# Will this change to a Trainium2 kernel pass its check?

The kernel runs 3 model parts in a row (gemma1b, dsv2, olmo1) on the 8 cores of one Trainium2 chip. It is written with Tile and Bass and kept as a source tree under src/, which a build step joins into one file. The check builds it, runs it in the instruction-level simulator with the race detector on, and compares the outputs with a reference. The source before the change passes.

## The change

~~~diff
--- a/src/common/exchange.py
+++ b/src/common/exchange.py
@@ -2,7 +2,7 @@
 from concourse.libnrt import get_dma_mask_from_physical, logical_to_physical_core_id, PhysicalAddress
 CHIP = [list(range(8))]
 class Round:
-    OPEN = 3
+    OPEN = 5
     def __init__(self, tc, into):
         self.tc, self.into, self.open = tc, into, []
     def __enter__(self):
--- a/src/dsv2/attn_out.py
+++ b/src/dsv2/attn_out.py
@@ -7,9 +7,9 @@
     a, z = (FIRST, OWN) if second else (0, FIRST)
     t = z - a
     parts, n = ((m.sums0, m.sums1), SPLIT) if second else ((m.sumsx,), TILES)
-    sq, out, root = (m.sqb, m.h2b, m.rsb) if second else (m.sqa, m.h2a, m.rsa)
-    banks, total = ((b[7], b[5]), b[6]) if second else ((b[0],), b[1])
-    uses = [*parts, m.x1, sq, root, out, m.y0a, c.ident, c.ones, c.gain, c.eps, total, *banks] + [m.hall2a, m.ha] * second
+    sq, outs, root = (m.sqb, (m.h2b0, m.h2b1), m.rsb) if second else (m.sqa, (m.h2a,), m.rsa)
+    banks, total = ((b[2], b[4]), b[5]) if second else ((b[0],), b[1])
+    uses = [*parts, m.x1, sq, root, *outs, m.y0a, c.ident, c.ones, c.gain, c.eps, total, *banks] + [m.hall2a, m.ha] * second
     with lanes.section("dsv2.attn_out", uses) as s:
         pe, act, dve = s.pe, s.act, s.dve
         s.warm()
@@ -28,8 +28,7 @@
             squared.append(act.up(norms.squares(nc, sq[:, tiles, :], m.x1[:, tiles, a:z])))
             nc.vector.wait_ge(dve.sem, x1)
             gains = norms.over_tokens(gain(c, "dsv2_g_m")[:, tiles], t)
-            sent = dve.up(nc.vector.tensor_tensor(out[:, tiles, :], m.x1[:, tiles, a:z], gains, ALU.mult))
-        s.free(dve, sent, out)
+            s.free(dve, dve.up(nc.vector.tensor_tensor(outs[i][:], m.x1[:, tiles, a:z], gains, ALU.mult)), outs[i])
         if second:
             s.free(dve, ffn_pack(nc, s, m), m.ha)
         for k in range(TILES):
--- a/src/dsv2/ffn.py
+++ b/src/dsv2/ffn.py
@@ -59,10 +59,9 @@
 def pack(nc, s, m):
     return s.dve.up(nc.vector.tensor_copy(m.ha[:].rearrange("p n (c t) -> p c n t", c=8), m.hall2a[:]))
 def pack_more(env, m):
-    for half, out in enumerate((m.hb0, m.hb1)):
-        with env.lanes.section("dsv2.pack_more", [m.hall2b, out]) as s:
-            tiles = slice(SPLIT * half, SPLIT * half + SPLIT)
-            s.dve.up(env.nc.vector.tensor_copy(out[:].rearrange("p n (c t) -> p c n t", c=8), m.hall2b[:, :, tiles, :]))
+    for arrived, out in ((m.hall2b0, m.hb0), (m.hall2b1, m.hb1)):
+        with env.lanes.section("dsv2.pack_more", [arrived, out]) as s:
+            s.dve.up(env.nc.vector.tensor_copy(out[:].rearrange("p n (c t) -> p c n t", c=8), arrived[:]))
 def lift_piece(env, m, first, last, split=0):
     nc, banks = env.nc, env.banks[:6] if split else env.banks[5 : 5 + min(3, last - first)]
     with env.lanes.section("dsv2.lift", [m.hb0, m.hb1, m.gate0, m.gate1, m.up0, m.up1, m.rootsb, m.act, m.hidb, *banks]) as s:
--- a/src/dsv2/plan.py
+++ b/src/dsv2/plan.py
@@ -46,13 +46,15 @@
     "sums1": (A + 27712, [128, 8, 8, 26], BF16),
     "x1": (A + 32480, [128, 16, 32], F32),
     "h2a": (A + 16352, [128, 16, 6], BF16),
-    "h2b": (A + 16544, [128, 16, 26], BF16),
+    "h2b0": (A + 16544, [128, 8, 26], BF16),
+    "h2b1": (A + 16960, [128, 8, 26], BF16),
     "rsa": (A + 13280, [128, 6], F32),
     "rsb": (A + 13312, [128, 26], F32),
     "rootsa": (CONST + 6112, [128, 8, 6], F32),
     "rootsb": (CONST + 2592, [128, 8, 26], F32),
     "hall2a": (A + 3328, [128, 8, 16, 6], BF16),
-    "hall2b": (A + 4864, [128, 8, 16, 26], BF16),
+    "hall2b0": (A + 4864, [128, 8, 8, 26], BF16),
+    "hall2b1": (A + 8192, [128, 8, 8, 26], BF16),
     "ha": (A + 17504, [128, 16, 48], BF16),
     "hb0": (A + 37088, [128, 8, 208], BF16),
     "hb1": (A + 40416, [128, 8, 208], BF16),
--- a/src/gemma1b/plan.py
+++ b/src/gemma1b/plan.py
@@ -65,7 +65,7 @@
     "partb": (A, [128, 8, 9, 16], BF16),
     "sumsa0": (A + 20544, [128, 8, 5, 32], BF16),
     "sumsa1": (A + 23104, [128, 8, 4, 32], BF16),
-    "sumsb": (A + 49792, [128, 8, 9, 16], BF16),
+    "sumsb": (W + 140800, [128, 8, 9, 16], BF16),
     "fold": (A + 11520, [128, 9, 32], F32),
     "fsq": (A + 12672, [128, 9, 32], BF16),
     "nat": (A + 20736, [128, 1152], BF16),
--- a/src/schedule.py
+++ b/src/schedule.py
@@ -112,7 +112,6 @@
         stream.gate()
         stream.batch(lifts[0])
         g_ffn.lift_waiting(env, g, 0, 1, 2)
-        warm.section(env, env.banks[7], 4)
         g_fold.start(env, g, 0)
         g_fold.start(env, g, 1)
         g_fold.finish(env, g, False, d.y0a)
@@ -140,7 +139,8 @@
     d_scores.run(env, d, g_ffn.lower_waiting(env, g))
 def dsv2_out(env, d, g, o):
     stream = env.stream
-    with Round(env.tc, [d.sumsx[:], d.sums0[:], d.sums1[:], d.hall2a[:], d.hall2b[:], g.sumsb[:], d.rootsa[:], d.rootsb[:]]) as r:
+    into = [d.sumsx[:], d.sums0[:], d.sums1[:], d.hall2a[:], d.hall2b0[:], d.hall2b1[:], d.rootsa[:], d.rootsb[:], g.sumsb[:]]
+    with Round(env.tc, into) as r:
         d_mix.start(env, d)
         r.scatter(0, d.partx[:])
         d_mix.products(env, d, 0)
@@ -150,12 +150,13 @@
         d_attn_out.run(env, d, False)
         r.gather(3, d.h2a[:])
         r.gather(6, d.rsa[:], "R p t -> S p R t")
+        d_attn_out.run(env, d, True)
+        r.gather(4, d.h2b0[:])
+        r.gather(5, d.h2b1[:])
+        r.gather(7, d.rsb[:], "R p t -> S p R t")
+        stream.sent(env.lanes)
         g_ffn.leave_lower(env, g)
-        r.scatter(5, g.partb[:])
-        d_attn_out.run(env, d, True)
-        r.gather(4, d.h2b[:])
-        r.gather(7, d.rsb[:], "R p t -> S p R t")
-        stream.sent(env.lanes)
+        r.scatter(8, g.partb[:])
         env.nc.scalar.preload_act_table_set(SILU)
         d_ffn.lift(env, d)
 def dsv2_ffn(env, d, g, o):
@@ -164,16 +165,9 @@
     stream.batch(*d_layer.lower_loads(env, d))
     more = o_layer.loads(env, o)
     stream.run((more["k"][:2], more["k"][2:]))
-    env.nc.scalar.preload_act_table_set(LOG_EXP)
-    warm.section(env, env.banks[7], 6)
-    g_fold.start(env, g)
     d_ffn.pack_more(env, d)
-    g_fold.finish(env, g, True, env.c.y0t)
-    env.nc.scalar.preload_act_table_set(SILU)
-    warm.section(env, env.banks[6], 4)
     d_ffn.lift_piece(env, d, 0, 3, split=SPLIT)
     d_ffn.lower(env, d)
-    g_output.rows(env, g)
 def settle(env, *last):
     env.nc.sync.clobber_nop([env.nc.sync.lower_ap(t[:]) for t in last])
 def tail(env, g, d, o, outs):
@@ -186,8 +180,7 @@
         env.stream.gate()
         more = o_layer.loads(env, o)
         env.stream.run((more["qkv"][:1], more["qkv"][1:]))
-        g_output.own(env, g, y0)
-        r.to_rank0(6, g.nat[:48, :], g_output.place(y0))
+        g_fold.start(env, g)
         d_ffn.lift_piece(env, d, 3, 6)
         nc.scalar.preload_act_table_set(LOG_EXP)
         d_fold.first(env, d)
@@ -200,8 +193,12 @@
         env.stream.run((more["v"][:2], more["v"][2:], more["wo"]))
         r.scatter(5, d.y1t[:, :, 0:6].rearrange("p (s n) t -> p s n t", s=8))
         o_scores.prepare(env, o)
+        g_fold.finish(env, g, True, env.c.y0t)
         for chunk in range(4):
             o_cache.run(env, o, chunk)
+        g_output.rows(env, g)
+        g_output.own(env, g, y0)
+        r.to_rank0(6, g.nat[:48, :], g_output.place(y0))
         d_ffn.lower_piece(env, d, 0, 4)
         o_token.run(env, o)
         d_ffn.lower_piece(env, d, 4, 9)
@@ -219,10 +216,10 @@
         r.to_rank0(7, d.nat0[:32, :], g_output.place(y1[0]))
         on_rank0(tc, lambda: d_output.store(env, y1, 0, outs[1]))
         d_fold.second(env, d, 1)
+        o_output.project(env, o)
+        r.to_rank0(9, o.y[:48, :], o_output.place(o.rows))
         d_output.rows(env, d, 1, outs[1], g_output.place)
         r.to_rank0(8, d.nat1[:32, :], g_output.place(y1[1]))
-        o_output.project(env, o)
-        r.to_rank0(9, o.y[:48, :], o_output.place(o.rows))
         o_output.store_own(env, o, outs[2])
         settle(env, d.sumsa, d.down, o.hall, o.mix, d.nat0, d.sumsb0, d.sumsb1, o.pt, o.p, o.new, o.st, o.s, o.hp, o.t, o.inv, o.vt, o.qr, o.prod,
                d.hidb, d.partb0, d.partb1, o.k0, o.k1, o.k2, o.k3, o.v0, o.v1, o.v2, o.v3, o.wq, o.wk, o.wv, *env.banks[:6])
~~~

## Review

The diff raises Round.OPEN from 3 to 5 and moves exchanges, folds and tile addresses. What follows in the second part of src/schedule.py, where the last fold, the outputs and the to_rank0 sends are moved?

~~~text
$ cat -n src/schedule.py | sed -n '160,239p'
160	        d_ffn.lift(env, d)
161	def dsv2_ffn(env, d, g, o):
162	    stream = env.stream
163	    stream.gate()
164	    stream.batch(*d_layer.lower_loads(env, d))
165	    more = o_layer.loads(env, o)
166	    stream.run((more["k"][:2], more["k"][2:]))
167	    env.nc.scalar.preload_act_table_set(LOG_EXP)
168	    warm.section(env, env.banks[7], 6)
169	    g_fold.start(env, g)
170	    d_ffn.pack_more(env, d)
171	    g_fold.finish(env, g, True, env.c.y0t)
172	    env.nc.scalar.preload_act_table_set(SILU)
173	    warm.section(env, env.banks[6], 4)
174	    d_ffn.lift_piece(env, d, 0, 3, split=SPLIT)
175	    d_ffn.lower(env, d)
176	    g_output.rows(env, g)
177	def settle(env, *last):
178	    env.nc.sync.clobber_nop([env.nc.sync.lower_ap(t[:]) for t in last])
179	def tail(env, g, d, o, outs):
180	    nc, tc = env.nc, env.tc
181	    y0, y1 = g_output.buffer(env), d_output.buffers(env)
182	    into = [d.sumsa[:], o.hall[:], o.mixall[:], d.sumsb0[:], d.sumsb1[:], o.res[:], y0[:], y1[0][:], y1[1][:], o.rows[:], o.roots[:]]
183	    with Round(tc, into) as r:
184	        r.scatter(0, d.parta[:])
185	        env.stream.sent(env.lanes)
186	        env.stream.gate()
187	        more = o_layer.loads(env, o)
188	        env.stream.run((more["qkv"][:1], more["qkv"][1:]))
189	        g_output.own(env, g, y0)
190	        r.to_rank0(6, g.nat[:48, :], g_output.place(y0))
191	        d_ffn.lift_piece(env, d, 3, 6)
192	        nc.scalar.preload_act_table_set(LOG_EXP)
193	        d_fold.first(env, d)
194	        o_entry.start(env, o, d.y1t)
195	        r.gather(1, o.h[:])
196	        o_entry.finish(env, o)
197	        r.gather(10, o.rs[:], "R p t -> S p R t")
198	        env.stream.sent(env.lanes)
199	        env.stream.gate()
200	        env.stream.run((more["v"][:2], more["v"][2:], more["wo"]))
201	        r.scatter(5, d.y1t[:, :, 0:6].rearrange("p (s n) t -> p s n t", s=8))
202	        o_scores.prepare(env, o)
203	        for chunk in range(4):
204	            o_cache.run(env, o, chunk)
205	        d_ffn.lower_piece(env, d, 0, 4)
206	        o_token.run(env, o)
207	        d_ffn.lower_piece(env, d, 4, 9)
208	        r.scatter(3, d.partb0[:])
209	        d_ffn.lower_piece(env, d, 9, 14, o_scores.products(env, o, each=4))
210	        o_scores.weights(env, o)
211	        d_ffn.lower_piece(env, d, 14, 16)
212	        r.scatter(4, d.partb1[:])
213	        o_scores.flip(env, o)
214	        o_mix.run(env, o)
215	        r.gather(2, o.mix[:])
216	        on_rank0(tc, lambda: g_output.store(env, y0, outs[0], after=r.last_send()))
217	        d_fold.second(env, d, 0)
218	        d_output.rows(env, d, 0, outs[1], g_output.place)
219	        r.to_rank0(7, d.nat0[:32, :], g_output.place(y1[0]))
220	        on_rank0(tc, lambda: d_output.store(env, y1, 0, outs[1]))
221	        d_fold.second(env, d, 1)
222	        d_output.rows(env, d, 1, outs[1], g_output.place)
223	        r.to_rank0(8, d.nat1[:32, :], g_output.place(y1[1]))
224	        o_output.project(env, o)
225	        r.to_rank0(9, o.y[:48, :], o_output.place(o.rows))
226	        o_output.store_own(env, o, outs[2])
227	        settle(env, d.sumsa, d.down, o.hall, o.mix, d.nat0, d.sumsb0, d.sumsb1, o.pt, o.p, o.new, o.st, o.s, o.hp, o.t, o.inv, o.vt, o.qr, o.prod,
228	               d.hidb, d.partb0, d.partb1, o.k0, o.k1, o.k2, o.k3, o.v0, o.v1, o.v2, o.v3, o.wq, o.wk, o.wv, *env.banks[:6])
229	        on_rank0(tc, lambda: (d_output.store(env, y1, 1, outs[1]), o_output.store(env, o, outs[2])))
230	        settle(env, d.nat1, d.y1t, o.y, o.yt, o.mixall, o.res, o.wo0, o.wo1, *env.banks[6:])
~~~

The diff moves a tile in src/gemma1b/plan.py and splits tiles in src/dsv2/plan.py. Which byte offsets and sizes do the tiles of src/gemma1b/plan.py have, and who lies at W + 140800, the new place of sumsb?

~~~text
$ cat -n src/gemma1b/plan.py | sed -n '1,80p'
1	from src.common.arena import BF16, CONST, F32, WEIGHT as W, WORK as A
2	TABLE = {
3	    "wk0": (W, [128, 4, 256], BF16),
4	    "wk1": (W + 2048, [128, 5, 256], BF16),
5	    "wv": (W + 4608, [128, 9, 256], BF16),
6	    "wq": (W + 9216, [128, 9, 256], BF16),
7	    "wo": (W + 13824, [128, 2, 1152], BF16),
8	    "gate": (W + 22080, [128, 9, 864], BF16),
9	    "up0": (W + 37632, [128, 4, 864], BF16),
10	    "up1": (W + 44544, [128, 5, 864], BF16),
11	    "down": (W + 53184, [128, 7, 1152], BF16),
12	    "xo": (A, [128, 1152], BF16),
13	    "xt": (A + 2304, [128, 9, 48], F32),
14	    "sq": (A + 4032, [128, 9, 48], BF16),
15	    "xg": (A + 4896, [128, 9, 48], F32),
16	    "rs": (A + 49600, [128, 48], F32),
17	    "kprod": (A + 6624, [128, 4, 48], F32),
18	    "ksq": (A + 7392, [128, 2, 48], BF16),
19	    "krs": (A + 7584, [128, 48], F32),
20	    "kvo": (A + 7776, [128, 4, 48], BF16),
21	    "kvall": (A + 8160, [128, 8, 4, 48], BF16),
22	    "xgo": (A + 11232, [128, 9, 48], BF16),
23	    "xq": (W + 69312, [128, 2, 1152], BF16),
24	    "sqq": (W + 73920, [128, 9, 192], BF16),
25	    "xgq": (A + 20544, [128, 9, 192], BF16),
26	    "vt": (A + 47008, [128, 2, 384], BF16),
27	    "v": (A + 43168, [128, 3, 256], BF16),
28	    "qprod": (A + 15168, [128, 4, 192], F32),
29	    "qsq": (A + 18240, [128, 2, 192], BF16),
30	    "rq": (A + 19008, [128, 2], F32),
31	    "rs2": (A + 19072, [128, 48], F32),
32	    "pause": (W + 79744, [128, 1024], BF16),
33	    "qt": (A + 19776, [128, 2, 192], BF16),
34	    "sm": (A + 20544, [128, 2, 384], F32),
35	    "p": (A + 23616, [128, 2, 384], BF16),
36	    "qraw": (A + 25920, [128, 2, 192], F32),
37	    "kraw": (A + 27456, [128, 2, 48], F32),
38	    "pt": (A + 28224, [128, 3, 192], BF16),
39	    "st": (A + 29376, [128, 16], F32),
40	    "mix": (A + 29440, [128, 2, 192], BF16),
41	    "yhead0": (A + 15168, [128, 8, 5, 24], BF16),
42	    "yhead1": (A + 17088, [128, 8, 4, 24], BF16),
43	    "ysums0": (A + 49792, [128, 8, 5, 24], BF16),
44	    "ysums1": (A + 51712, [128, 8, 4, 24], BF16),
45	    "t": (A + 30208, [128, 9, 48], F32),
46	    "h2": (A + 31936, [128, 9, 32], BF16),
47	    "h2c": (A + 32512, [128, 9, 16], BF16),
48	    "x1": (A + 45280, [128, 9, 32], F32),
49	    "x1b": (CONST + 1920, [128, 9, 16], F32),
50	    "hall": (A + 32800, [128, 8, 9, 32], BF16),
51	    "hallc": (A + 37408, [128, 8, 9, 16], BF16),
52	    "roots": (A + 13280, [128, 8, 32], F32),
53	    "rootsc": (A + 14304, [128, 8, 16], F32),
54	    "eps2": (CONST + 2496, [128, 48], BF16),
55	    "root": (A + 14816, [128, 32], F32),
56	    "rootc": (A + 14944, [128, 16], F32),
57	    "xtg": (A + 20544, [128, 9, 48], F32),
58	    "ygg": (A + 22272, [128, 9, 48], F32),
59	    "gg": (A + 24000, [128, 9], F32),
60	    "act": (A, [128, 3, 256], F32),
61	    "hida": (A + 3072, [128, 7, 256], BF16),
62	    "hidb": (A + 52096, [128, 7, 128], BF16),
63	    "parta0": (A + 6912, [128, 8, 5, 32], BF16),
64	    "parta1": (A + 9472, [128, 8, 4, 32], BF16),
65	    "partb": (A, [128, 8, 9, 16], BF16),
66	    "sumsa0": (A + 20544, [128, 8, 5, 32], BF16),
67	    "sumsa1": (A + 23104, [128, 8, 4, 32], BF16),
68	    "sumsb": (A + 49792, [128, 8, 9, 16], BF16),
69	    "fold": (A + 11520, [128, 9, 32], F32),
70	    "fsq": (A + 12672, [128, 9, 32], BF16),
71	    "nat": (A + 20736, [128, 1152], BF16),
72	}
~~~

Tile sumsb spans 8 x 9 x 16 x 2 = 2304 bytes, from W + 140800 to W + 143104. Which files make up src/, so that the other plan can be opened?

~~~text
$ wc -l src/*
     1 src/NAME
   206 src/build.py
    22 src/common/arena.py
    37 src/common/consts.py
    11 src/common/env.py
    50 src/common/exchange.py
   134 src/common/ffn.py
    17 src/common/leave.py
    17 src/common/norms.py
   108 src/common/order.py
   123 src/common/setup.py
    25 src/common/softmax.py
    48 src/common/stream.py
    14 src/common/tables.py
     9 src/common/warm.py
    41 src/dsv2/attn_out.py
     9 src/dsv2/config.py
    77 src/dsv2/ffn.py
    16 src/dsv2/fold.py
    37 src/dsv2/keys.py
    49 src/dsv2/latent.py
    39 src/dsv2/layer.py
    42 src/dsv2/mix.py
    14 src/dsv2/output.py
    71 src/dsv2/plan.py
    44 src/dsv2/queries.py
    31 src/dsv2/scores.py
    50 src/gemma1b/attn_out.py
    12 src/gemma1b/config.py
    51 src/gemma1b/entry.py
    57 src/gemma1b/ffn.py
    37 src/gemma1b/fold.py
    29 src/gemma1b/heads.py
    42 src/gemma1b/keys.py
    14 src/gemma1b/layer.py
    20 src/gemma1b/mix.py
    19 src/gemma1b/output.py
    72 src/gemma1b/plan.py
    27 src/gemma1b/queries.py
    30 src/gemma1b/scores.py
    17 src/main.py
    25 src/olmo1/cache.py
    10 src/olmo1/config.py
    25 src/olmo1/entry.py
    13 src/olmo1/layer.py
    27 src/olmo1/mix.py
    25 src/olmo1/output.py
    37 src/olmo1/plan.py
    61 src/olmo1/scores.py
    34 src/olmo1/token.py
   230 src/schedule.py
  2256 total
~~~

Which tiles of src/olmo1/plan.py lie in A + 11520 to A + 13248 and in W + 140800 to W + 143104?

~~~text
$ cat -n src/olmo1/plan.py | sed -n '1,37p'
1	from src.common.arena import BF16, CONST, F32, WEIGHT as W, WORK as A
2	TABLE = {
3	    **{f"k{i}": (W + 71424 + 6144 * i, [128, 24, 128], BF16) for i in range(4)},
4	    **{f"v{i}": (W + 46848 + 6144 * i, [128, 24, 128], BF16) for i in range(4)},
5	    "wq": (W + 96000, [128, 16, 256], BF16),
6	    "wk": (W + 104192, [128, 16, 256], BF16),
7	    "wv": (W + 138752, [128, 16, 256], BF16),
8	    "wo0": (W + 112384, [128, 8, 256], BF16),
9	    "wo1": (W + 146944, [128, 8, 256], BF16),
10	    "mean": (A + 3264, [128, 6], F32),
11	    "cen": (A + 2496, [128, 16, 6], F32),
12	    "sq": (A + 20320, [128, 16, 6], BF16),
13	    "rs": (A + 20704, [128, 6], F32),
14	    "roots": (CONST + 6304, [128, 8, 6], F32),
15	    "h": (A + 20512, [128, 16, 6], BF16),
16	    "hall": (A + 13280, [128, 8, 16, 6], BF16),
17	    "hp": (A + 17504, [128, 16, 48], BF16),
18	    "qk": (A + 14816, [128, 192], BF16),
19	    "turned": (A + 15200, [128, 192], F32),
20	    "qr": (A + 15968, [128, 192], BF16),
21	    "vt": (A + 16352, [128, 96], F32),
22	    "prod": (A + 16736, [128, 96], F32),
23	    "s": (A + 17120, [128, 96], F32),
24	    "st": (A + 17504, [128, 16], F32),
25	    "p": (A + 17568, [128, 128], BF16),
26	    "inv": (A + 17824, [128, 96], F32),
27	    "ps": (A + 11520, [128, 128], BF16),
28	    "pt": (A + 11776, [128, 2, 96], BF16),
29	    "new": (A + 18528, [128, 128], F32),
30	    "t": (A + 19040, [128, 96], F32),
31	    "mix": (A + 19424, [128, 2, 48], BF16),
32	    "mixall": (A + 52256, [128, 8, 2, 48], BF16),
33	    "res": (A + 30400, [128, 8, 2, 6], BF16),
34	    "yt": (A + 30592, [128, 96], BF16),
35	    "rows": (A + 7424, [128, 1792], BF16),
36	    "y": (A + 31296, [128, 256], BF16),
37	}
~~~

The moved tail work runs g_fold.start before d_ffn.lift_piece and g_fold.finish before o_cache.run. Which tiles, banks and engines does src/gemma1b/fold.py use in start and finish?

~~~text
$ cat -n src/gemma1b/fold.py | sed -n '1,37p'
1	from src.common import ffn, norms
2	from src.common.consts import ALU, gain
3	from src.gemma1b.config import FIRST, OWN, SPLIT, TILES
4	PARTS = ((0, SPLIT), (SPLIT, TILES))
5	def _view(m, second):
6	    a, z = (FIRST, OWN) if second else (0, FIRST)
7	    return z - a, m.fsq[:, :, : z - a], m.fold[:, :, : z - a]
8	def start(env, m, part=None):
9	    nc, c, second = env.nc, env.c, part is None
10	    t, sq, yg = _view(m, second)
11	    (a, z), sums, bank = ((0, TILES), m.sumsb, env.banks[7]) if second else (PARTS[part], (m.sumsa0, m.sumsa1)[part], env.banks[7 - part])
12	    with env.lanes.section("gemma.fold", [sums, m.fold, m.fsq, c.ident, c.gain, bank]) as s:
13	        s.warm()
14	        full = ffn.fold(nc, s.pe, c.ident, bank[:, : (z - a) * t], lambda r: sums[:, r, :, :])
15	        y = bank[:, : (z - a) * t].rearrange("p (n t) -> p n t", n=z - a)
16	        nc.scalar.wait_ge(s.pe.sem, full)
17	        got = s.act.up(norms.squares(nc, sq[:, a:z, :], y))
18	        s.free(s.act, got, m.fsq)
19	        nc.vector.wait_ge(s.act.sem, got)
20	        s.dve.up(nc.vector.tensor_tensor(yg[:, a:z, :], y, norms.over_tokens(gain(c, "gemma1b_g_m2")[:, a:z], t), ALU.mult))
21	def finish(env, m, second, out):
22	    nc, c, bank = env.nc, env.c, env.banks[6 if second else 5]
23	    t, sq, yg = _view(m, second)
24	    x1 = m.x1b if second else m.x1
25	    eps2 = m.eps2[:, FIRST:] if second else m.eps2[:, :FIRST]
26	    with env.lanes.section("gemma.folded", [m.fold, m.fsq, m.rs2, m.eps2, x1, out, c.ident, c.ones, bank]) as s:
27	        s.warm()
28	        nc.tensor.matmul(bank[:, :t], c.ident[:, :], eps2, start=True, stop=False)
29	        for k in range(TILES):
30	            last = nc.tensor.matmul(bank[:, :t], c.ones[:, :], sq[:, k, :], start=False, stop=k == TILES - 1)
31	        root = norms.root(nc, s, m.rs2[:, :t], bank[:, :t], 0.0, (s.pe, s.pe.up(last)))
32	        nc.vector.wait_ge(s.act.sem, root)
33	        scaled = s.dve.up(nc.vector.tensor_tensor(yg, yg, norms.over_tiles(m.rs2[:, :t], TILES), ALU.mult))
34	        nc.vector.wait_ge(s.dve.sem, scaled)
35	        dst = out[:, :, FIRST:] if out is c.y0t else out[:]
36	        s.free(s.dve, s.dve.up(nc.vector.tensor_tensor(dst, yg, x1[:], ALU.add)), out)
37	        s.tick(s.dve)
~~~

The olmo1 plan puts wv at W + 138752 with 16 x 256 x 2 = 8192 bytes, to W + 146944, which contains all of the new sumsb. Does the qkv load that tail runs at line 188, now ahead of the moved g_fold.start, write wv?

~~~text
$ cat -n src/olmo1/layer.py | sed -n '1,13p'
1	from src.olmo1.config import CHUNK
2	def loads(env, m):
3	    rows = lambda name: env.ins["olmo1_" + name].rearrange("(k p) n -> p k n", p=128)
4	    cache = lambda name: env.ins["olmo1_" + name].rearrange("b h (s j) e -> (h s) b (j e)", j=2)
5	    wide = lambda t: t[:].rearrange("p (b x) e -> p b (x e)", x=2)
6	    chunks = lambda cached, tensors: [(t, cached[:, CHUNK // 2 * i : CHUNK // 2 * (i + 1), :], wide(t)) for i, t in enumerate(tensors)]
7	    wo = rows("w_o")
8	    return {
9	        "k": chunks(cache("k_past"), (m.k0, m.k1, m.k2, m.k3)),
10	        "qkv": [(m.wq, rows("w_q")), (m.wk, rows("w_k")), (m.wv, rows("w_v"))],
11	        "v": chunks(cache("v_past"), (m.v0, m.v1, m.v2, m.v3)),
12	        "wo": [(m.wo0, wo[:, 0:8, :]), (m.wo1, wo[:, 8:16, :])],
13	    }
~~~

Yes: layer.py line 10 with schedule.py line 188 loads wv before the moved fold. What do the docs say of overlapping tensors placed at fixed offsets, and of reading a tensor whose bytes another has taken?

~~~text
$ grep -rnE 'overlap|alias|alloc_sbuf_tensor_at|uninit|clobber|stale' docs
(library or docs, not printed)
~~~

The docs search pointed to 02-tile.md, lines 154 to 160. Does Tile order the later fold after the wv load?

~~~text
$ cat -n docs/trainium-docs/programming-models/02-tile.md | sed -n '135,175p'
(library or docs, not printed)
~~~

02-tile.md line 154 says that, outside a section's body and at its edges, Tile orders accesses to tensors which alloc_sbuf_tensor_at put on shared bytes under different names as it orders overlapping accesses to one tensor. Which lines in lib/concourse tie a read of SBUF to the tensor that owns or last wrote those bytes?

~~~text
$ grep -rnE 'another tensor|other tensor|different tensor|last writ(er|ten by)|wrong tensor|now holds|tensor_owner|(never|not) (been )?written|recycled' lib/concourse
(library or docs, not printed)
~~~

The lib search pointed to bass_interp_rust.pyi line 462 on reads of another tensor's bytes. Which banks hold the products of lower_waiting until leave_lower in src/gemma1b/ffn.py, now that attn_out runs between them?

~~~text
$ cat -n src/gemma1b/ffn.py | sed -n '1,57p'
1	from src.common import ffn
2	from src.common.consts import ACT
3	from src.gemma1b.config import FIRST, HIDDEN_TILES, LATE, OWN, SPLIT, TILES
4	TILES_ROWS = [(i, rows) for i, (_, rows) in enumerate(HIDDEN_TILES)]
5	AT = [at for at, _ in HIDDEN_TILES]
6	ROWS = [rows for _, rows in HIDDEN_TILES]
7	MORE = 8 * (OWN - FIRST)
8	WAIT = {0: (0, 1), 1: (2, 3), 2: (4, 5), 4: (6,)}
9	LOWER_WAIT = (6, 7)
10	def _weights(m):
11	    gate = lambda i, k: m.gate[:, k, AT[i] : AT[i] + ROWS[i]]
12	    return gate, lambda i, k: m.up0[:, k, AT[i] : AT[i] + ROWS[i]] if k < LATE else m.up1[:, k - LATE, AT[i] : AT[i] + ROWS[i]]
13	def _lift(nc, s, m, banks, tiles, hid, moving, columns, root):
14	    return ffn.lift(
15	        nc, s, banks, tiles, TILES, *_weights(m), moving,
16	        ACT.Gelu_apprx_tanh, lambda i: m.act[:, i, :], lambda i: hid[: ROWS[i], i, :], columns, root=root,
17	    )
18	def _down(m):
19	    return lambda n, k: m.down[: ROWS[k], k, 128 * n : 128 * n + 128]
20	def _lower(nc, s, m, banks, outs, hid, out, ready, columns, halves=None, between=None):
21	    ffn.lower(
22	        nc, s, banks, outs, len(ROWS), _down(m),
23	        lambda k: hid[: ROWS[k], k, :], ready,
24	        out, columns, lambda bank: bank.rearrange("p (c t) -> p c t", c=8), halves, between,
25	    )
26	def first(env, m, more, late):
27	    nc, b = env.nc, env.banks
28	    uses = [m.hall, m.roots, m.gate, m.up0, m.up1, m.down, m.act, m.hida, m.parta0, m.parta1, *b[:7]]
29	    uses += {id(t): t for t in more}.values()
30	    with env.lanes.section("gemma.ffn", uses) as s:
31	        s.warm()
32	        ready = _lift(nc, s, m, b[0:3], TILES_ROWS, m.hida, lambda k: m.hall[:, :, k, :], 8 * FIRST, m.roots[:])
33	        out = ffn.in_halves(SPLIT, m.parta0, m.parta1)
34	        _lower(nc, s, m, b[3:7], range(TILES), m.hida, out, ready, 8 * FIRST, (SPLIT, m.parta0, m.parta1), lambda i: late(s, i))
35	def lift_waiting(env, m, *tiles):
36	    place = {i: (env.banks[b], 2 * MORE * j) for b, group in WAIT.items() for j, i in enumerate(group)}
37	    banks = {id(place[i][0]): place[i][0] for i in tiles}.values()
38	    with env.lanes.section("gemma.lift", [m.hallc, m.gate, m.up0, m.up1, *banks]) as s:
39	        ffn.lift_waiting(env.nc, s, tiles, TILES, *_weights(m), lambda k: m.hallc[:, :, k, :], place.get, MORE)
40	def leave_waiting(env, m):
41	    groups = [(env.banks[b], tiles, ROWS[tiles[-1]]) for b, tiles in WAIT.items()]
42	    with env.lanes.section("gemma.leave", [m.act, m.hidb, m.rootsc, *(bank for bank, _, _ in groups)]) as s:
43	        ffn.leave_waiting(env.nc, s, groups, MORE, ACT.Gelu_apprx_tanh, m.act, lambda tiles: m.hidb[:, tiles[0] : tiles[-1] + 1, :], m.rootsc[:])
44	def lower_waiting(env, m):
45	    banks = [env.banks[i] for i in LOWER_WAIT]
46	    work = lambda s: ffn.lower_waiting(env.nc, s, range(len(banks) * 4), len(ROWS), _down(m), lambda k: m.hidb[: ROWS[k], k, :], lambda n: (banks[n // 4], MORE * (n % 4)), MORE)
47	    return (m.hidb, m.down, *banks), work
48	def leave_lower(env, m):
49	    nc, banks = env.nc, [env.banks[i] for i in LOWER_WAIT]
50	    first = 4 * len(banks)
51	    with env.lanes.section("gemma.leave", [m.hidb, m.down, m.partb, *banks, env.banks[3]]) as s:
52	        wide = lambda bank, n: bank[:, : MORE * n].rearrange("p (n c t) -> p c n t", n=n, c=8)
53	        s.act.up(nc.scalar.copy(m.partb[:, :, 0:4, :], wide(banks[0], 4)))
54	        s.dve.up(nc.vector.tensor_copy(m.partb[:, :, 4:8, :], wide(banks[1], 4)))
55	        last = ffn.lower_waiting(nc, s, range(first, TILES), len(ROWS), _down(m), lambda k: m.hidb[: ROWS[k], k, :], lambda n: (env.banks[3], MORE * (n - first)), MORE)
56	        nc.scalar.wait_ge(s.pe.sem, last)
57	        s.act.up(nc.scalar.copy(m.partb[:, :, first:, :], wide(env.banks[3], TILES - first)))
~~~

Is the check on reads active by default, and does it raise for bytes of another tensor?

~~~text
$ cat -n lib/concourse/bass_interp_rust.pyi | sed -n '452,475p'
(library or docs, not printed)
~~~

leave_lower uses banks 6, 7 and 3 and the second run of attn_out now 2, 4 and 5, so they are disjoint; the stub confirms that reading another tensor's bytes raises by default. g.fold spans A + 11520 to A + 12672 and stays live until the moved g_fold.finish, while o.ps lies at A + 11520 and o.pt at A + 11776. Does o_scores.prepare, which runs between start and finish, write either of them?

~~~text
$ cat -n src/olmo1/scores.py | sed -n '1,61p'
1	from concourse import mybir
2	from src.common.arena import half
3	from src.common.consts import ACT, ALU
4	from src.olmo1.config import CHUNK, HALF, PAIRS, SCALE, SEQS, cached
5	def products(env, m, each=3):
6	    nc, c, b = env.nc, env.c, env.banks
7	    keys = (m.k0, m.k1, m.k2, m.k3)
8	    def steps(s):
9	        for _ in range(12):
10	            yield
11	        nc.tensor.matmul(b[3][:PAIRS, 0:1], m.prod[:, :], c.ones32[:, :], start=True, stop=True)
12	        for pair in range(PAIRS):
13	            chunk, at = divmod(cached(pair), CHUNK)
14	            last = nc.tensor.matmul(b[0][:, pair : pair + 1], keys[chunk][:, at, :], m.qr[:, pair : pair + 1], start=True, stop=True)
15	            if pair % each == each - 1 and pair < PAIRS - 1:
16	                yield
17	        nc.vector.wait_ge(s.pe.sem, s.pe.up(last))
18	        copied = s.dve.up(nc.vector.tensor_copy(m.s[:], b[0][:, :PAIRS]))
19	        for _ in range(5):
20	            yield
21	        nc.tensor.wait_ge(s.dve.sem, copied)
22	        done = s.pe.up(nc.tensor.transpose(b[1][:PAIRS, :128], m.s[:, :], c.ident32[:, :]))
23	        s.free(s.pe, done, b[1], b[3])
24	    return (*keys, m.qr, m.s, m.prod, c.ident32, c.ones32, b[0], b[1], b[3]), steps
25	def weights(env, m):
26	    nc, b = env.nc, env.banks
27	    with env.lanes.section("olmo.weights", [m.st, m.p, m.ps, m.new, b[1], b[3]]) as s:
28	        act, dve = s.act, s.dve
29	        st = lambda i: m.st[:PAIRS, i : i + 1]
30	        a = dve.up(nc.vector.reduce_max(st(0), b[1][:PAIRS, :128], axis=mybir.AxisListType.X))
31	        nc.vector.wait_ge(dve.sem, a)
32	        a = dve.up(nc.vector.tensor_tensor(st(1), st(0), b[3][:PAIRS, 0:1], ALU.max))
33	        nc.vector.wait_ge(dve.sem, a)
34	        a = dve.up(nc.vector.tensor_scalar(st(2), st(1), -SCALE, None, ALU.mult))
35	        nc.scalar.wait_ge(dve.sem, a)
36	        act.up(nc.scalar.activation(m.p[:PAIRS, :], b[1][:PAIRS, :128], ACT.Exp, bias=st(2), scale=SCALE))
37	        e = act.up(nc.scalar.activation(st(3), b[3][:PAIRS, 0:1], ACT.Exp, bias=st(2), scale=SCALE))
38	        nc.vector.wait_ge(act.sem, e)
39	        dve.up(nc.vector.tensor_copy(m.ps[:PAIRS, HALF:], m.p[:PAIRS, :HALF]))
40	        dve.up(nc.vector.tensor_copy(m.ps[:PAIRS, :HALF], m.p[:PAIRS, HALF:]))
41	        dve.up(nc.vector.tensor_copy(m.new[:PAIRS, :], st(3).to_broadcast([PAIRS, 128])))
42	def prepare(env, m):
43	    env.nc.gpsimd.memset(m.pt[:], 0.0)
44	def flip(env, m):
45	    nc, c, b = env.nc, env.c, env.banks
46	    with env.lanes.section("olmo.flip", [m.p, m.ps, m.pt, m.new, c.ident, c.ident32, c.ones, b[2], b[4], b[6]]) as s:
47	        pe, act, dve = s.pe, s.act, s.dve
48	        flipped = pe.up(nc.tensor.transpose(half(b[2])[:, :PAIRS], m.p[:PAIRS, :], c.ident[:PAIRS, :PAIRS]))
49	        flopped = pe.up(nc.tensor.transpose(half(b[6])[:, :PAIRS], m.ps[:PAIRS, :], c.ident[:PAIRS, :PAIRS]))
50	        nc.tensor.matmul(b[4][:, :PAIRS], m.new[:PAIRS, :], c.ident32[:PAIRS, :PAIRS], start=True, stop=True)
51	        nc.vector.wait_ge(pe.sem, flipped)
52	        nc.scalar.wait_ge(pe.sem, flopped)
53	        for h in range(2):
54	            rows, cols = slice(64 * h, 64 * h + 64), slice(SEQS * h, SEQS * h + SEQS)
55	            plain = dve.up(nc.vector.tensor_copy(m.pt[rows, h, cols], half(b[2])[rows, cols]))
56	            other = act.up(nc.scalar.copy(m.pt[rows, 1 - h, cols], half(b[6])[rows, cols]))
57	        nc.tensor.wait_ge(dve.sem, plain)
58	        nc.tensor.wait_ge(act.sem, other)
59	        for j in range(2):
60	            last = nc.tensor.matmul(b[4][:, 128 : 128 + PAIRS], c.ones[:, :], m.pt[:, j, :], start=j == 0, stop=j == 1)
61	        pe.up(last)
~~~

The answer is yes: prepare clears o.pt, A + 11776 to A + 12160, inside g.fold, before the moved finish reads it. Does the check stop at the fold's read of sumsb after the wv load, a bad read?

## Verdict

1. The change puts g.sumsb at W + 140800 to W + 143104 and moves g_fold.start and finish into tail.
2. o.wv occupies W + 138752 to W + 146944 (olmo1/plan.py line 7), all of sumsb's bytes. olmo1/layer.py line 10 puts wv in qkv; schedule.py line 188 loads it before the moved start. Before, start ran in dsv2_ffn and sumsb lay outside wv.
3. sumsb and wv are such aliases, placed under different names, so at the edges of the sections the load likely waits for sumsb's arrival and the fold for the load: likely no race and no cycle. The fold matmuls (gemma1b/fold.py line 14) then read bytes last written through wv. The interpreter stub says that such a read raises by default. This risk weighs most.
4. A second one: o_scores.prepare clears o.pt (A + 11776 to A + 12160) between start and finish, inside g.fold (A + 11520 to A + 12672), which fold.py line 33 reads.
5. Banks: leave_lower reads 6, 7 and writes 3; the second run of attn_out now takes 2, 4, 5, so the held products survive.
6. The halves are adjacent: h2b0 ends at A + 16960, h2b1 at A + 17376; hall2b0 ends at A + 8192, hall2b1 at A + 11520.

Forecast: bad read.

## The check

~~~text
tile_stack_gemma1b_dsv2_olmo1.py: 49 modules, 2097 lines
E   concourse.bass_interp.WorkerFailure: Worker process crashed during simulation: 2 (exit code 1), 3 (exit code 1), 4 (exit code 1)
E   Worker 2 raised RuntimeError: Attempt to read data for sbuf tensor timed_kernel/gemma_sumsb_176 (id: 89) accessed memory that's potentially conflicting with
E     - timed_kernel/olmo_wv_260 (debug: Some(OpDebugInfo(OpDebugInfoData { op_name: None, tensorizer_id: None, filename: Some("tile_stack_gemma1b_dsv2_olmo1.py"), lineno: Some(22), bass_funcname: Some("common_arena__Arena.lay"), kernel_name: Some("test_tile_stack_gemma1b_dsv2_olmo1:timed_kernel"), 
E    [len(self.mem_ids) = 215]
E   caused by RuntimeError: in instruction I-2715: OpDebugInfo(OpDebugInfoData { op_name: None, tensorizer_id: None, filename: Some("tile_stack_gemma1b_dsv2_olmo1.py"), lineno: Some(87), bass_funcname: Some("common_order__Engine.__getattr__.<locals>.call"), kernel_name: Some("test_tile_stack_gemma1b_dsv2_olmo1:timed_kernel"), 
E   (The other workers' errors are in this exception's `raised`, and on stderr.)
1 failed
~~~

## Finding the cause

The check stopped on gemma_sumsb sharing bytes with olmo_wv, so the answer was bad read. The interval between start and finish of the moved fold also needs review. Which tiles and banks does src/olmo1/entry.py write in it?

~~~text
$ cat -n src/olmo1/entry.py | sed -n '1,25p'
1	from src.common import norms
2	from src.common.consts import ALU, gain
3	from src.olmo1.config import OWN, TILES, WIDTH
4	def start(env, m, x):
5	    nc, c, bank = env.nc, env.c, env.banks[6]
6	    with env.lanes.section("olmo.centre", [x, m.mean, m.cen, m.h, m.sq, c.ones, c.gain, bank]) as s:
7	        pe, act, dve = s.pe, s.act, s.dve
8	        s.warm()
9	        mine = x[:, :, :OWN]
10	        total = pe.up(norms.total(nc, c.ones, bank[:, :OWN], lambda k: x[:, k, :OWN], TILES))
11	        nc.vector.wait_ge(pe.sem, total)
12	        mean = dve.up(nc.vector.tensor_scalar(m.mean[:], bank[:, :OWN], -1.0 / WIDTH, None, ALU.mult))
13	        nc.vector.wait_ge(dve.sem, mean)
14	        cen = dve.up(nc.vector.tensor_tensor(m.cen[:], mine, norms.over_tiles(m.mean[:], TILES), ALU.add))
15	        nc.scalar.wait_ge(dve.sem, cen)
16	        s.free(act, act.up(norms.squares(nc, m.sq[:], m.cen[:])), m.sq)
17	        nc.vector.wait_ge(dve.sem, cen)
18	        s.free(dve, dve.up(nc.vector.tensor_tensor(m.h[:], m.cen[:], norms.over_tokens(gain(c, "olmo1_g_a"), OWN), ALU.mult)), m.h)
19	        s.tick(dve)
20	def finish(env, m):
21	    nc, c, bank = env.nc, env.c, env.banks[7]
22	    with env.lanes.section("olmo.entry", [m.sq, m.rs, c.ones, c.eps, bank]) as s:
23	        total = s.pe.up(norms.total(nc, c.ones, bank[:, :OWN], lambda k: m.sq[:, k, :], TILES))
24	        s.free(s.act, norms.root(nc, s, m.rs[:], bank[:, :OWN], c.eps[:, 2:3], (s.pe, total)), m.rs)
25	        s.tick(s.act)
~~~

The same interval holds d_fold.first, and its second half runs after the moved send of g.nat. Which tiles and banks does src/dsv2/fold.py use?

~~~text
$ cat -n src/dsv2/fold.py | sed -n '1,16p'
1	from src.common import ffn
2	from src.common.consts import ALU
3	from src.dsv2.config import FIRST, OWN, SPLIT, TILES
4	def _run(env, m, name, sums, tiles, a, z, bank):
5	    nc, c = env.nc, env.c
6	    t, n = z - a, tiles.stop - tiles.start
7	    with env.lanes.section(name, [sums, m.x1, m.y1t, c.ident, bank]) as s:
8	        full = ffn.fold(nc, s.pe, c.ident, bank[:, : n * t], lambda r: sums[:, r, :, :])
9	        y = bank[:, : n * t].rearrange("p (n t) -> p n t", n=n)
10	        nc.vector.wait_ge(s.pe.sem, full)
11	        s.dve.up(nc.vector.tensor_tensor(m.y1t[:, tiles, a:z], y, m.x1[:, tiles, a:z], ALU.add))
12	def first(env, m):
13	    _run(env, m, "dsv2.fold", m.sumsa, slice(0, TILES), 0, FIRST, env.banks[5])
14	def second(env, m, half):
15	    tiles = slice(SPLIT * half, SPLIT * half + SPLIT)
16	    _run(env, m, "dsv2.fold", (m.sumsb0, m.sumsb1)[half], tiles, FIRST, OWN, env.banks[half])
~~~

The moved g_output.rows takes banks 4 and 7 behind the cache chunks. Which banks does src/olmo1/cache.py hold across its sections?

~~~text
$ cat -n src/olmo1/cache.py | sed -n '1,25p'
1	from src.common.arena import half
2	from src.olmo1.config import CHUNK, HALF
3	BANKS = ((0, 1, 2), (3, 4, 0), (1, 2, 3), (4, 0, 1))
4	def run(env, m, chunk):
5	    nc, c, b = env.nc, env.c, [env.banks[i] for i in BANKS[chunk]]
6	    keys = (m.k0, m.k1, m.k2, m.k3)[chunk]
7	    with env.lanes.section("olmo.cache", [keys, c.ident, *b]) as s:
8	        pe, act, dve = s.pe, s.act, s.dve
9	        freed = []
10	        for g, at in enumerate(range(0, CHUNK, 8)):
11	            bank = half(b[g % len(b)])
12	            if g >= len(b):
13	                line, count = freed[g - len(b)]
14	                nc.tensor.wait_ge(line.sem, count)
15	            for i in range(8):
16	                end = nc.tensor.transpose(bank[:, 128 * i : 128 * i + 128], keys[:, at + i, :], c.ident[:, :])
17	            full = pe.up(end)
18	            order = lambda ap, names: ap.rearrange(f"p ({names} s) -> p b j h s", b=4, j=2, h=2, s=HALF)
19	            dst, got = order(keys[:, at : at + 8, :].rearrange("p n e -> p (n e)"), "b h j"), order(bank[:, :], "b j h")
20	            if (g + chunk) % 2:
21	                nc.vector.wait_ge(pe.sem, full)
22	                freed.append((dve, dve.up(nc.vector.tensor_copy(dst, got))))
23	            else:
24	                nc.scalar.wait_ge(pe.sem, full)
25	                freed.append((act, act.up(nc.scalar.copy(dst, got))))
~~~

o_token.run follows the moved rows. Which banks and tiles does src/olmo1/token.py expect to hold values from before them?

~~~text
$ cat -n src/olmo1/token.py | sed -n '1,34p'
1	from src.common.ffn import times_root
2	from src.common.consts import ALU
3	from src.olmo1.config import HEADS, PAIRS, SEQS, TILES
4	def run(env, m):
5	    nc, lanes, c, b = env.nc, env.lanes, env.c, env.banks
6	    uses = [m.hall, m.hp, m.wq, m.wk, m.wv, m.qk, m.turned, m.qr, m.vt, m.prod, m.roots, c.turn64, c.gain, *b[:3]]
7	    with lanes.section("olmo.token", uses) as s:
8	        pe, act, dve = s.pe, s.act, s.dve
9	        nc.tensor.wait_ge(dve.sem, dve.up(nc.vector.tensor_copy(m.hp[:].rearrange("p n (c t) -> p c n t", c=8), m.hall[:])))
10	        for i, w in enumerate((m.wq, m.wk, m.wv)):
11	            bank = b[0] if i < 2 else b[1]
12	            for h in range(HEADS):
13	                at = PAIRS * (i % 2) + SEQS * h
14	                for k in range(TILES):
15	                    last = nc.tensor.matmul(bank[:, at : at + SEQS], w[:, k, 128 * h : 128 * h + 128], m.hp[:, k, :], start=k == 0, stop=k == TILES - 1)
16	            if i:
17	                full = pe.up(last)
18	            if i == 1:
19	                nc.scalar.wait_ge(pe.sem, full)
20	                qk = act.up(nc.scalar.copy(m.qk[:], b[0][:, : 2 * PAIRS]))
21	        nc.tensor.wait_ge(act.sem, qk)
22	        swapped = pe.up(nc.tensor.matmul(b[2][:, : 2 * PAIRS], c.turn64[:, :], m.qk[:, :], start=True, stop=True))
23	        groups = lambda ap: ap.rearrange("p (i c) -> p i c", c=SEQS)
24	        nc.vector.wait_ge(pe.sem, swapped)
25	        t = dve.up(nc.vector.tensor_scalar(m.turned[:], b[2][:, : 2 * PAIRS], c.gain[:, 93:94], None, ALU.mult))
26	        nc.vector.wait_ge(act.sem, qk)
27	        nc.vector.wait_ge(dve.sem, t)
28	        t = dve.up(nc.vector.scalar_tensor_tensor(m.turned[:], b[0][:, : 2 * PAIRS], c.gain[:, 92:93], m.turned[:], ALU.mult, ALU.add))
29	        nc.vector.wait_ge(dve.sem, t)
30	        t = dve.up(times_root(nc, groups(m.qr[:]), groups(m.turned[:]), m.roots[:]))
31	        nc.vector.wait_ge(dve.sem, t)
32	        dve.up(nc.vector.tensor_tensor(m.prod[:], m.qr[:, :PAIRS], m.qr[:, PAIRS:], ALU.mult))
33	        nc.vector.wait_ge(pe.sem, full)
34	        dve.up(times_root(nc, groups(m.vt[:]), groups(b[1][:, :PAIRS]), m.roots[:]))
~~~

A new home for sumsb must be dead from dsv2_out to the fold. Where in src/ are d.sm and o.wo1, which both start at W + 146944, used?

~~~text
$ grep -rnE 'm\.sm\b|m\.wo1|wo1|m\.sqall|d\.sm\b' src
src/olmo1/output.py:6:    with lanes.section("olmo.project", [m.mixall, m.wo0, m.wo1, m.res, m.yt, m.y, c.ident, b[6], b[7]]) as s:
src/olmo1/output.py:10:                    w = (m.wo0, m.wo1)[r // 4][:, 2 * (r % 4) + h, 128 * n : 128 * n + 128]
src/olmo1/layer.py:12:        "wo": [(m.wo0, wo[:, 0:8, :]), (m.wo1, wo[:, 8:16, :])],
src/olmo1/plan.py:9:    "wo1": (W + 146944, [128, 8, 256], BF16),
src/gemma1b/scores.py:6:    uses = [m.qt, m.rq, m.kvall, m.vt, m.v, m.sm, m.p, m.pt, m.st, c.mask1, c.ident, *b[:5]]
src/gemma1b/scores.py:20:        groups = [(b[g][:ROWS, :384], c.mask1[:ROWS, g, :], m.sm[:ROWS, g, :], m.p[:ROWS, g, :], m.st[:ROWS, 4 * g : 4 * g + 4], ready[g]) for g in range(2)]
src/schedule.py:227:        settle(env, d.nat1, d.y1t, o.y, o.yt, o.mixall, o.res, o.wo0, o.wo1, *env.banks[6:])
src/dsv2/queries.py:15:    with env.lanes.section("dsv2.squares", [m.yall, m.sqall]) as s:
src/dsv2/queries.py:16:        s.dve.up(env.nc.vector.tensor_tensor(m.sqall[:].rearrange("p k (c j) -> p c k j", c=8), m.yall[:], m.yall[:], ALU.mult))
src/dsv2/queries.py:22:            last = nc.tensor.matmul(bank[:, q : q + 1], m.sqall[:, k, 128 * q : 128 * q + 128], c.weights2[:, twice : twice + 1], start=k == 0, stop=k == G - 1)
src/dsv2/queries.py:26:    uses = [m.q, m.t, m.sqall, m.rsq, c.turn32, c.cos2, c.sin2, c.weights2, c.eps, b[0], *(b[i] for i in BANK.values()), b[7]]
src/dsv2/scores.py:5:    with lanes.section("dsv2.scores", [m.q, m.rsq, m.kn, m.kr, m.sm, m.p, m.pt, m.st, m.v, c.mask2, c.ident, *b[:6], *beside[0]]) as s:
src/dsv2/scores.py:12:            groups.append((b[i][:, :256], c.mask2[:, i % 2, :], m.sm[:, i, :], m.p[:, i, :], m.st[:, 4 * i : 4 * i + 4], full))
~~~

The moved fold and its output use fold, fsq, rs2, x1b, eps2, y0t and nat, all now needed later. Which lines in src/ name them or the constants placed beside them?

~~~text
$ grep -rnE 'y0t|x1b|eps2|CONST \+|CONST,|\.pt\b|\.ps\b' src
src/olmo1/mix.py:7:    with env.lanes.section("olmo.mix", [*values, m.pt, m.vt, m.t, m.inv, m.mix, b[4], b[5]]) as s:
src/olmo1/mix.py:13:                last = nc.tensor.matmul(both(b[5][:, :PAIRS])[:, :, q], values[chunk][:, at + j, :], both(m.pt[:, j, :])[:, :, q], start=j == 0, stop=j == 1)
src/olmo1/plan.py:1:from src.common.arena import BF16, CONST, F32, WEIGHT as W, WORK as A
src/olmo1/plan.py:14:    "roots": (CONST + 6304, [128, 8, 6], F32),
src/olmo1/scores.py:27:    with env.lanes.section("olmo.weights", [m.st, m.p, m.ps, m.new, b[1], b[3]]) as s:
src/olmo1/scores.py:39:        dve.up(nc.vector.tensor_copy(m.ps[:PAIRS, HALF:], m.p[:PAIRS, :HALF]))
src/olmo1/scores.py:40:        dve.up(nc.vector.tensor_copy(m.ps[:PAIRS, :HALF], m.p[:PAIRS, HALF:]))
src/olmo1/scores.py:43:    env.nc.gpsimd.memset(m.pt[:], 0.0)
src/olmo1/scores.py:46:    with env.lanes.section("olmo.flip", [m.p, m.ps, m.pt, m.new, c.ident, c.ident32, c.ones, b[2], b[4], b[6]]) as s:
src/olmo1/scores.py:49:        flopped = pe.up(nc.tensor.transpose(half(b[6])[:, :PAIRS], m.ps[:PAIRS, :], c.ident[:PAIRS, :PAIRS]))
src/olmo1/scores.py:55:            plain = dve.up(nc.vector.tensor_copy(m.pt[rows, h, cols], half(b[2])[rows, cols]))
src/olmo1/scores.py:56:            other = act.up(nc.scalar.copy(m.pt[rows, 1 - h, cols], half(b[6])[rows, cols]))
src/olmo1/scores.py:60:            last = nc.tensor.matmul(b[4][:, 128 : 128 + PAIRS], c.ones[:, :], m.pt[:, j, :], start=j == 0, stop=j == 1)
src/gemma1b/mix.py:5:    with env.lanes.section("gemma.mix", [m.v, m.pt, m.mix, m.wo, m.yhead0, m.yhead1, *b[:2], *b[3:8]]) as s:
src/gemma1b/mix.py:10:                last = nc.tensor.matmul(b[part][:, :Q], m.v[:, i, 128 * part : 128 * part + 128], m.pt[:, i, :], start=i == 0, stop=i == 2)
src/gemma1b/output.py:7:    with env.lanes.section("gemma.rows", [c.y0t, c.ident, m.nat, b[4], b[7]]) as s:
src/gemma1b/output.py:8:        leave.rows(env.nc, s, (b[4], b[7]), c.ident, lambda k: c.y0t[:, k, :], OWN, TILES, m.nat)
src/gemma1b/plan.py:1:from src.common.arena import BF16, CONST, F32, WEIGHT as W, WORK as A
src/gemma1b/plan.py:49:    "x1b": (CONST + 1920, [128, 9, 16], F32),
src/gemma1b/plan.py:54:    "eps2": (CONST + 2496, [128, 48], BF16),
src/gemma1b/fold.py:24:    x1 = m.x1b if second else m.x1
src/gemma1b/fold.py:25:    eps2 = m.eps2[:, FIRST:] if second else m.eps2[:, :FIRST]
src/gemma1b/fold.py:26:    with env.lanes.section("gemma.folded", [m.fold, m.fsq, m.rs2, m.eps2, x1, out, c.ident, c.ones, bank]) as s:
src/gemma1b/fold.py:28:        nc.tensor.matmul(bank[:, :t], c.ident[:, :], eps2, start=True, stop=False)
src/gemma1b/fold.py:35:        dst = out[:, :, FIRST:] if out is c.y0t else out[:]
src/gemma1b/scores.py:6:    uses = [m.qt, m.rq, m.kvall, m.vt, m.v, m.sm, m.p, m.pt, m.st, c.mask1, c.ident, *b[:5]]
src/gemma1b/scores.py:30:            dve.up(nc.vector.tensor_copy(m.pt[:, :, ROWS * g : ROWS * g + ROWS], half(b[2 + g])[:, 0 : 3 * ROWS].rearrange("p (i q) -> p i q", i=3)))
src/gemma1b/attn_out.py:6:    uses = [m.ysums0, m.ysums1, c.ident, m.sq, m.xg, m.rs, m.root, m.rootc, m.eps2, m.t, m.xt, m.xtg, m.ygg, m.gg, m.x1, m.x1b, m.h2, m.h2c, c.ones, c.gain, c.eps, *b[4:8]]
src/gemma1b/attn_out.py:33:        for g, sent, x1, into, bank in zip(groups, (m.h2, m.h2c), (m.x1, m.x1b), (m.root, m.rootc), (b[5], b[4])):
src/gemma1b/attn_out.py:49:            dve.up(nc.vector.tensor_scalar(m.eps2[:, g], bank[:, g], EPS[0], EPS[0], ALU.add, ALU.mult))
src/schedule.py:138:    env.nc.gpsimd.tensor_copy(env.c.y0t[:, :, :OWN], d.y0a[:])
src/schedule.py:196:        g_fold.finish(env, g, True, env.c.y0t)
src/schedule.py:224:        settle(env, d.sumsa, d.down, o.hall, o.mix, d.nat0, d.sumsb0, d.sumsb1, o.pt, o.p, o.new, o.st, o.s, o.hp, o.t, o.inv, o.vt, o.qr, o.prod,
src/common/arena.py:4:CONST, WORK, WEIGHT, END = 0, 7616, 61696, 212800
src/common/consts.py:3:from src.common.arena import BF16, CONST, F32
src/common/consts.py:15:    "ident": (CONST, [128, 128], BF16),
src/common/consts.py:16:    "ones": (CONST + 256, [128, 128], BF16),
src/common/consts.py:17:    "ident32": (CONST + 512, [128, 128], F32),
src/common/consts.py:18:    "turn32": (CONST + 1024, [128, 128], BF16),
src/common/consts.py:19:    "turn64": (CONST + 1280, [128, 128], BF16),
(59 lines in all)
~~~

o.wo1 is read in o_output.project, past the fold, and d.sm in d_scores.run, before dsv2_out; between start and finish, entry and d_fold.first write none of g.fold, leaving o.pt. Does anything in src/common place a tile above W + 146944?

~~~text
$ grep -rnE 'WEIGHT|\(W \+|\bW\b|SCRATCH|alloc_sbuf|_at\(|": \(' src/common
src/common/arena.py:4:CONST, WORK, WEIGHT, END = 0, 7616, 61696, 212800
src/common/arena.py:19:            out[name] = self.nc.alloc_sbuf_tensor_at(f"{prefix}_{name}", shape, dtype, offset=self.base + at)
src/common/setup.py:3:from src.common.arena import BF16, F32, WEIGHT, half
src/common/setup.py:7:AT = WEIGHT + 138752
src/common/setup.py:9:    "grow": (AT, [128, 128], BF16),
src/common/setup.py:10:    "norm": (AT + 11520, [128, 9], BF16),
src/common/setup.py:11:    "norm32": (AT + 11552, [128, 9], F32),
src/common/setup.py:12:    "key1": (AT + 256, [128, 8, 48], I32),
src/common/setup.py:13:    "diag": (AT + 1792, [128, 128], I32),
src/common/setup.py:14:    "late": (AT + 8448, [128, 2, 384], BF16),
src/common/setup.py:15:    "own": (AT + 3328, [128, 2, 128], BF16),
src/common/setup.py:16:    "query": (AT + 7424, [128, 2, 2, 128], BF16),
src/common/setup.py:17:    "turns": (AT + 3840, [128, 256], F32),
src/common/setup.py:18:    "grow2": (AT + 4864, [128, 128], BF16),
src/common/setup.py:19:    "key2": (AT + 5120, [128, 8, 32], I32),
src/common/setup.py:20:    "cs2": (AT + 6144, [128, 2, 2, 32], BF16),
src/common/setup.py:21:    "cs2r": (AT + 6400, [128, 2, 2, 4, 32], BF16),
src/common/consts.py:8:    "gemma1b_g_a": (0, 9, 1.0, 1.0), "gemma1b_g_a2": (9, 9, 1.0, D1), "gemma1b_g_m": (18, 9, 1.0, D1), "gemma1b_g_m2": (27, 9, 1.0, D1),
src/common/consts.py:9:    "gemma1b_g_kn": (36, 2, 0.0, 16.0), "gemma1b_g_qn": (38, 2, 0.0, 1.0),
src/common/consts.py:10:    "dsv2_g_a": (40, 16, 0.0, 1.0), "dsv2_g_m": (56, 16, 0.0, D2), "dsv2_g_c": (72, 4, 0.0, math.sqrt(512.0)), "olmo1_g_a": (76, 16, 0.0, D2),
src/common/consts.py:15:    "ident": (CONST, [128, 128], BF16),
src/common/consts.py:16:    "ones": (CONST + 256, [128, 128], BF16),
src/common/consts.py:17:    "ident32": (CONST + 512, [128, 128], F32),
src/common/consts.py:18:    "turn32": (CONST + 1024, [128, 128], BF16),
src/common/consts.py:19:    "turn64": (CONST + 1280, [128, 128], BF16),
src/common/consts.py:20:    "gain": (CONST + 1536, [128, ROWS], F32),
src/common/consts.py:21:    "mask1": (CONST + 1920, [128, 2, 384], BF16),
src/common/consts.py:22:    "mask2": (CONST + 3456, [128, 2, 256], BF16),
src/common/consts.py:23:    "cos2": (CONST + 4480, [128, 256], BF16),
src/common/consts.py:24:    "sin2": (CONST + 4992, [128, 256], BF16),
src/common/consts.py:25:    "pos": (CONST + 5504, [128, 6], F32),
src/common/consts.py:26:    "eps": (CONST + 7424, [128, 6], F32),
src/common/consts.py:27:    "ones32": (CONST + 7456, [128, 1], F32),
src/common/consts.py:28:    "weights2": (CONST + 7488, [128, 2], BF16),
src/common/consts.py:29:    "cs1": (CONST + 5536, [128, 2, 48], BF16),
src/common/consts.py:30:    "csq": (CONST + 5728, [128, 2, 192], BF16),
src/common/consts.py:31:    "y0t": (CONST + 6528, [128, 9, 48], BF16),
~~~

src/common/setup.py places its tables from W + 138752, and gemma_attention uses them ahead of the rounds concerned; apart from these, no W tile read besides d.sqall, d.sm and o.wo1 spans W + 146944 to W + 149248. Does moving sumsb there and clearing o.pt after finish let the check pass?

The message names a read of gemma_sumsb in bytes last written through olmo_wv. The plan change put sumsb at W + 140800 to W + 143104, inside o.wv, W + 138752 to W + 146944. In tail, the qkv batch at line 182 of the changed schedule loads wv (olmo1/layer.py line 10), and the moved g_fold.start reads sumsb after it. The scatter's data is already lost. W + 146944 is free in that interval: d.sm ended in d_scores, and o.wo1 is loaded after start. The same move made g.fold, A + 11520 to A + 12672, live across o_scores.prepare, which clears o.pt at A + 11776 to A + 12160 before g_fold.finish reads fold. That clear has to follow finish.

~~~diff
--- a/src/gemma1b/plan.py
+++ b/src/gemma1b/plan.py
@@ -65,7 +65,7 @@
     "partb": (A, [128, 8, 9, 16], BF16),
     "sumsa0": (A + 20544, [128, 8, 5, 32], BF16),
     "sumsa1": (A + 23104, [128, 8, 4, 32], BF16),
-    "sumsb": (W + 140800, [128, 8, 9, 16], BF16),
+    "sumsb": (W + 146944, [128, 8, 9, 16], BF16),
     "fold": (A + 11520, [128, 9, 32], F32),
     "fsq": (A + 12672, [128, 9, 32], BF16),
     "nat": (A + 20736, [128, 1152], BF16),
--- a/src/schedule.py
+++ b/src/schedule.py
@@ -192,8 +192,8 @@
         env.stream.gate()
         env.stream.run((more["v"][:2], more["v"][2:], more["wo"]))
         r.scatter(5, d.y1t[:, :, 0:6].rearrange("p (s n) t -> p s n t", s=8))
+        g_fold.finish(env, g, True, env.c.y0t)
         o_scores.prepare(env, o)
-        g_fold.finish(env, g, True, env.c.y0t)
         for chunk in range(4):
             o_cache.run(env, o, chunk)
         g_output.rows(env, g)
~~~

The check likely passes: sumsb keeps its bytes until the fold has read them, and fold keeps its bytes until finish. What stays less certain is the effect of six open sends, which the lines read do not bound.

~~~text
tile_stack_gemma1b_dsv2_olmo1.py: 49 modules, 2097 lines
Relative error of output 0 in the simulator: 5.162e-03
Relative error of output 1 in the simulator: 6.758e-03
Relative error of output 2 in the simulator: 7.625e-03
1 passed
~~~

The fix was run again with one part left out at a time (lines of the changed kernel):
- src/gemma1b/plan.py:68: needed; without it: E   concourse.bass_interp.WorkerFailure: Worker process crashed during simulation: 1 (exit code 1), 3 (exit code 1)
- src/schedule.py:195: needed; without it: E   concourse.bass_interp.WorkerFailure: Worker process crashed during simulation: 1 (exit code 1), 2 (exit code 1), 3 (exit code 1), 4 (exit code 1), 5 (exit code 1), 6 (exit code 1), 7 (exit code 1)
- src/schedule.py:196: needed; without it: E   concourse.bass_interp.WorkerFailure: Worker process crashed during simulation: 1 (exit code 1), 2 (exit code 1), 3 (exit code 1), 4 (exit code 1), 5 (exit code 1), 6 (exit code 1), 7 (exit code 1)

## Why

The change placed g.sumsb at W + 140800 to W + 143104 in src/gemma1b/plan.py, inside o.wv, and moved the last g_fold.start in src/schedule.py behind the qkv batch that loads o.wv. The check stopped on a read of gemma_sumsb conflicting with olmo_wv. The move also left g.fold live across o_scores.prepare, which clears o.pt inside its bytes. With sumsb at W + 146944 and finish ahead of prepare, the check passed. With any one of the three changed lines left out, workers crashed; those outputs name no tile, so the o.pt mechanism rests on the source lines. In the failing run sumsb was read after a load into the bytes it shared with o.wv; before the change and in the version that passed, sumsb lay outside o.wv and g_fold.finish preceded the clear of o.pt.

Read before the verdict: src/schedule.py:160-239, src/gemma1b/plan.py:1-80, src/olmo1/plan.py:1-37, src/gemma1b/fold.py:1-37, src/olmo1/layer.py:1-13, docs/trainium-docs/programming-models/02-tile.md:135-175, src/gemma1b/ffn.py:1-57, lib/concourse/bass_interp_rust.pyi:452-475, src/olmo1/scores.py:1-61.
